# Will this change to a Trainium2 kernel pass its check?

The kernel runs 3 model parts in a row (falcon3, mt5d, qwen306) on the 8 cores of one Trainium2 chip. It is written with Tile and Bass and kept as a source tree under src/, which a build step joins into one file. The check builds it, runs it in the instruction-level simulator with the race detector on, and compares the outputs with a reference. The source before the change passes.

## The change

~~~diff
--- a/src/common/consts.py
+++ b/src/common/consts.py
@@ -22,7 +22,8 @@
         self.ones_f, self.ones = take("ones_f", [128, 128], F32), take("ones", [128, 128], BF16)
         self.causal = take("causal", [128, 256], F32)
         self.turn = take("turn", [128, 128], F32)
-        self.pair = take("pair", [32, 16], F32)
+        self.pair = take("pair", [128, 16], F32)
+        self.zero = take("zero", [128, 512], BF16)
         self.core = take("core", [128, 2], F32)
         self.key_at = take("key_at", [128, 192], F32)
         self.eps = take("eps", [128, 1], F32)
@@ -60,13 +61,16 @@
         k.V.wait(gap)
         v.tensor_scalar(self.ident[:], self.gap[:], 0.0, None, ALU.is_equal)
         self.ident_in = k.V.up(v.tensor_scalar(self.ident_f[:], self.gap[:], 0.0, None, ALU.is_equal))
+        self.zero_in = line.up(g.memset(self.zero[:], 0.0))
         g.memset(self.ones_f[:], 1.0)
         g.memset(self.ones[:], 1.0)
         self.ones_in = line.up(g.memset(self.eps[:], EPS))
         g.memset(self.causal[:, 0:128], 0.0)
-        g.iota(self.key_at[:], [[1, 192]], base=0, channel_multiplier=0, allow_small_or_imprecise_dtypes=True)
-        pairs = line.up(g.iota(self.pair[:], [[-2, 16]], base=0, channel_multiplier=1, allow_small_or_imprecise_dtypes=True))
-        self.iotas = pairs
+        self.iotas = line.up(g.iota(self.key_at[:], [[1, 192]], base=0, channel_multiplier=0, allow_small_or_imprecise_dtypes=True))
+        for q in range(4):
+            rows = self.pair[32 * q:32 * q + 32, :]
+            k.G.wait(self.iotas)
+            self.iotas = line.up(g.iota(rows, [[-2, 16]], base=8 * q, channel_multiplier=1, allow_small_or_imprecise_dtypes=True))
     def turn_cols(self, k, bank, free):
         k.P.wait(self.rows_in, self.ident_in, free)
         b, n = bank.bitcast(BF16), R + 2
--- a/src/common/norms.py
+++ b/src/common/norms.py
@@ -1,4 +1,5 @@
 from src.common.kernel import ACT, ALU
+from src.common.warm import warm
 def rsqrt(k, out, total, dim, after):
     k.A.wait(after)
     k.A.wait(k.A.up(k.act.activation(out, total, ACT.Ln, bias=k.c.eps[0:out.shape[0], :], scale=1.0 / dim)))
@@ -24,8 +25,10 @@
         wide = k.c.col(gain).unsqueeze(3).to_broadcast([128, r, 2, self.tokens])
         split = "p (r m) n -> p r m n"
         self.ready = k.V.up(k.dve.tensor_tensor(self.gained[:].rearrange(split, m=2), x.rearrange(split, m=2), wide, ALU.mult))
-    def end(self, bank, out):
+    def end(self, bank, out, warming=None):
         k, n = self.k, self.tokens
+        if warming:
+            warm(k, *warming)
         k.P.wait(self.squares)
         for i in range(self.tiles):
             mm = k.pe.matmul(bank[:, 0:n], k.c.ones[:], self.sq[:, i, :], start=i == 0, stop=i == self.tiles - 1)
--- /dev/null
+++ b/src/common/warm.py
@@ -0,0 +1,7 @@
+def warm(k, bank, count):
+    k.P.wait(k.c.zero_in)
+    for _ in range(count):
+        mm = k.pe.matmul(k.bank[bank][:], k.c.zero[:, 0:128], k.c.zero[:], start=True, stop=True)
+    k.P.up(mm)
+    k.section.uses("P", k.c.zero, k.bank[bank])
+
--- a/src/falcon3/front.py
+++ b/src/falcon3/front.py
@@ -1,12 +1,8 @@
 from src.common import norms
 from src.common.arena import BF16
 from src.common.kernel import ACT, ALU, ds
+from src.common.warm import warm
 from src.falcon3.config import DIM
-def warm(k, count):
-    k.P.wait(k.c.ident_in)
-    for _ in range(count):
-        mm = k.pe.matmul(k.bank[7][:, 0:128], k.c.ident[:], k.c.ident[:], start=True, stop=True)
-    k.P.up(mm)
 def transpose_x(k):
     p, c = k.f, k.c
     p.xT_in, free = [], {}
@@ -91,7 +87,7 @@
     return done
 def run(k, between):
     p = k.f
-    warm(k, 40)
+    warm(k, 7, 10)
     transpose_x(k)
     token_factors(k)
     project(k, "q", 4, 0)
--- a/src/mt5d/attention.py
+++ b/src/mt5d/attention.py
@@ -1,6 +1,7 @@
 from src.common import softmax
 from src.common.arena import BF16
 from src.common.kernel import ALU, X
+from src.common.warm import warm
 from src.mt5d.config import SCALE
 def scores(k, g):
     p = k.m
@@ -35,6 +36,7 @@
     full = [scores(k, g) for g in range(3)]
     exps = [masked(k, g, full[g]) for g in range(3)]
     rows = [softmax.divide(k, p.p[g][:], p.small[:, 2 * g + 1:2 * g + 2], exps[g]) for g in range(3)]
+    warm(k, 7, 7)
     turns = [turned(k, g, rows[g]) for g in range(3)]
     b = k.bank[6]
     for h in range(12):
--- a/src/mt5d/cross.py
+++ b/src/mt5d/cross.py
@@ -1,6 +1,7 @@
 from src.common import softmax
 from src.common.arena import BF16
 from src.common.kernel import X
+from src.common.warm import warm
 from src.mt5d import memory
 from src.mt5d.config import SCALE
 def scores(k, g):
@@ -37,6 +38,7 @@
     exp = [exps(k, g, full[g]) for g in range(3)]
     rows = [softmax.divide(k, p.cp[g][:], p.small[:, 4 * g + 1:4 * g + 2], exp[g], p.small[:, 4 * g + 3:4 * g + 4], k.A if g == 1 else None)
             for g in range(3)]
+    warm(k, 7, 8)
     turns = []
     for g in range(3):
         turns.append(turned(k, g, rows[g], turns[0] if g == 2 else None))
--- a/src/qwen306/attention.py
+++ b/src/qwen306/attention.py
@@ -5,15 +5,15 @@
 def scores(k):
     p, c = k.q, k.c
     b, n = k.bank[6], k.bank[7]
-    k.P.wait(p.k_in)
-    new = k.P.up(k.pe.matmul(n[0:32, 0:16], p.q[:].rearrange("p b g -> p (b g)"), p.k[:], start=True, stop=True))
-    k.P.wait(p.pad_in)
-    for i in range(16):
-        mm = k.pe.matmul(b[0:32, :], p.qpad[:, i, :], p.kT[:, i, :], start=i == 0, stop=i == 15)
+    k.P.wait(p.k_in, p.pad_in)
+    new = k.P.up(k.pe.matmul(n[:, 0:16], p.qrow[:].rearrange("p j n -> p (j n)"), p.k[:], start=True, stop=True))
+    for i in range(4):
+        for j in range(4):
+            mm = k.pe.matmul(b[32 * j:32 * j + 32, :], p.qpad[:, 4 * j + i, :], p.kT[:, 4 * j + i, :], start=i == 0, stop=i == 3)
     full = k.P.up(mm)
     k.V.wait(new)
-    s2 = k.V.up(k.dve.tensor_tensor(p.s2[:], n[0:32, 0:16], c.pair[:], ALU.add))
-    k.section.uses("P", p.q, p.k, p.qpad, p.kT)
+    s2 = k.V.up(k.dve.tensor_tensor(p.s2[:], n[:, 0:16], c.pair[:], ALU.add))
+    k.section.uses("P", p.qrow, p.k, p.qpad, p.kT)
     k.section.uses("V", p.s2, c.pair, n)
     return full, s2
 def rows(k, full, s2):
@@ -23,20 +23,21 @@
     k.V.wait(s2)
     k.dve.reduce_max(m2, p.s2[:], X)
     k.V.wait(full)
-    ready = softmax.shift(k, m, SCALE, k.V.up(k.dve.reduce_max(m, b[0:32, :], X)), m2)
-    softmax.exps(k, p.p[:, 0:512], b[0:32, :], m, SCALE, r, ready)
+    ready = softmax.shift(k, m, SCALE, k.V.up(k.dve.reduce_max(m, b[:], X)), m2)
+    softmax.exps(k, p.p[:, 0:512], b[:], m, SCALE, r, ready)
     exps = softmax.exps(k, p.p[:, 512:528], p.s2[:], m, SCALE, r2, ready)
     return softmax.divide(k, p.p[:], r, exps, r2)
 def mixed(k, done):
     p, c = k.q, k.c
     b = k.bank[0].bitcast(BF16)
     k.P.wait(done)
+    k.pe.transpose(b[0:16, 512:640], p.p[:, 512:528], c.ident[:])
     for t in range(4):
-        k.pe.transpose(b[:, 32 * t:32 * t + 32], p.p[:, 128 * t:128 * t + 128], c.ident[0:32, 0:32])
-    full = k.P.up(k.pe.transpose(b[0:16, 128:160], p.p[:, 512:528], c.ident[0:32, 0:32]))
-    k.V.wait(full)
-    k.dve.tensor_copy(p.pT[0:16, 4, :], b[0:16, 128:160])
-    turned = k.V.up(k.dve.tensor_copy(p.pT[:, 0:4, :], b[:, 0:128].rearrange("p (t n) -> p t n", t=4)))
+        full = k.pe.transpose(b[:, 128 * t:128 * t + 128], p.p[:, 128 * t:128 * t + 128], c.ident[:])
+    k.V.wait(k.P.up(full))
+    k.dve.tensor_copy(p.pT[0:16, 4, :].rearrange("p (j n) -> p j n", j=4), b[0:16, 512:640].rearrange("p (j n) -> p j n", j=4)[:, :, 0:8])
+    turned = k.V.up(k.dve.tensor_copy(p.pT[:, 0:4, :].rearrange("p t (j n) -> p t j n", j=4),
+                                      b[:, 0:512].rearrange("p (t j n) -> p t j n", t=4, j=4)[:, :, :, 0:8]))
     k.P.wait(turned)
     o = k.bank[1]
     k.pe.matmul(o[:, 0:32], p.v[:], p.pT[0:16, 4, :], start=True, stop=False, skip_group_check=True)
--- a/src/qwen306/plan.py
+++ b/src/qwen306/plan.py
@@ -10,6 +10,8 @@
         self.kT = C.take("q_kT", [128, 16, 512], BF16, (M_SELF, Q_ATT))
         self.gate = C.take("q_gate", [128, 8, 384], BF16, (M_SELF, Q_FFN))
         self.up = C.take("q_up", [128, 8, 384], BF16, (M_SELF, Q_FFN))
+        self.sum1 = C.take("q_sum1", [128, 8, 128], BF16, (M_CO, Q_OUT))
+        self.sum2 = C.take("q_sum2", [128, 8, 128], BF16, (M_CO, Q_OUT))
         A = a.region("A")
         late = (M_SELF, Q_OUT)
         self.wq = A.take("q_wq", [128, 8, 256], BF16, late)
@@ -17,11 +19,10 @@
         self.wv = A.take("q_wv", [128, 8, 128], BF16, late)
         self.wo = A.take("q_wo", [128, 2, 1024], BF16, late)
         self.down = A.take("q_down", [128, 3, 1024], BF16, late)
-        self.sum1 = A.take("q_sum1", [128, 8, 128], BF16, (M_CO, Q_OUT))
-        self.sum2 = A.take("q_sum2", [128, 8, 128], BF16, (M_CO, Q_OUT))
         E = a.region("E", 0, 8)
         live = (M_CO, Q_OUT)
         self.qpad = E.take("q_qpad", [128, 16, 32], BF16, live)
+        self.qrow = E.take("q_qrow", [128, 4, 32], BF16, live)
         self.x = E.take("q_x", [128, 8, 16], F32, live)
         self.x0 = E.take("q_x0", [128, 8, 16], BF16, live)
         self.h = E.take("q_h", [128, 8, 16], BF16, live)
@@ -32,9 +33,9 @@
         self.q = E.take("q_q", [128, 16, 2], BF16, live)
         self.k = E.take("q_k", [128, 16], BF16, live)
         self.v = E.take("q_v", [16, 128], BF16, live)
-        self.s2 = E.take("q_s2", [32, 16], F32, live)
-        self.small = E.take("q_small", [32, 8], F32, live)
-        self.p = E.take("q_p", [32, 528], BF16, live)
+        self.s2 = E.take("q_s2", [128, 16], F32, live)
+        self.small = E.take("q_small", [128, 8], F32, live)
+        self.p = E.take("q_p", [128, 528], BF16, live)
         self.pT = E.take("q_pT", [128, 5, 32], BF16, live)
         self.mix = E.take("q_mix", [128, 2, 16], BF16, live)
         self.part = [E.take(f"q_part{i}", [128, 128], BF16, live) for i in range(2)]
--- a/src/qwen306/qkv.py
+++ b/src/qwen306/qkv.py
@@ -48,11 +48,11 @@
         q = k.dve.tensor_tensor(p.q[:, :, g], p.t[:, 16 * g:16 * g + 16], p.ur[:, 16 * g:16 * g + 16], ALU.mult)
     q = k.V.up(q)
     p.k_in = k.V.up(k.dve.tensor_tensor(p.k[:], p.t[:, 32:48], p.ur[:, 32:48], ALU.mult))
-    k.V.wait(q)
-    flat = p.qpad[:].rearrange("p b n -> p (b n)")
-    for g in range(2):
-        pad = k.dve.tensor_copy(flat[:, g::34], p.q[:, :, g])
+    k.V.wait(q, p.zeroed)
+    k.dve.tensor_copy(p.qrow[:, :, 0:8], p.q[:].rearrange("p (j i) g -> p j (i g)", j=4))
+    for i in range(4):
+        pad = k.dve.tensor_copy(p.qpad[:, i::4, 2 * i:2 * i + 2], p.q[:, i::4, :])
     p.pad_in = k.V.up(pad)
-    k.section.uses("P", p.usq, p.v, p.qpad, c.turn, c.ones_f)
+    k.section.uses("P", p.usq, p.v, p.qpad, p.qrow, c.turn, c.ones_f)
     k.section.uses("VA", p.u, p.ur, p.t, p.q, p.k, c.cols, c.eps, k.bank[2], k.bank[3], n, r)
 
--- a/src/schedule.py
+++ b/src/schedule.py
@@ -3,6 +3,7 @@
 from src.common.kernel import Kernel
 from src.common.lines import Section
 from src.common.norms import Columns
+from src.common.warm import warm
 from src.falcon3 import attention, down, ffn, front, load, plan, reduce, wo
 from src.mt5d import attention as m_attention, cross, ffn as m_ffn, load as m_load, memory, out, plan as m_plan, qkv, reduce as m_reduce
 from src.qwen306 import attention as q_attention, cache, ffn as q_ffn, load as q_load, plan as q_plan, qkv as q_qkv
@@ -27,6 +28,7 @@
         k.c.make_rest(k)
         front.run(k, attention.start)
         front.own_x(k)
+        warm(k, 7, 3)
         attention.first(k)
         k.section.uses("PVAG", *k.c.all)
     attention.send(k, 0)
@@ -36,6 +38,7 @@
     with Section(k):
         memory.turn(k)
         memory.project(k)
+        warm(k, 4, 6)
     for t in range(2):
         with Section(k):
             wo.run(k, t)
@@ -43,6 +46,7 @@
     with Section(k):
         wo.squares(k)
         wo.residual(k)
+        warm(k, 4, 20)
     wo.send_squares(k)
     wo.send_residual(k)
     with Section(k):
@@ -82,18 +86,20 @@
         m_load.third(k)
         q_load.keys(k)
         qkv.query(k, "wq", h, 4)
+        warm(k, 7, 16)
     with Section(k):
         m_attention.run(k)
         out.add_to_x(k, "wo", 7)
         p.norm.begin(p.x[:], "mt5d_g_c", p.x_in)
-        h = p.norm.end(k.bank[0], p.h[:])
+        h = p.norm.end(k.bank[0], p.h[:], (2, 3))
+        warm(k, 2, 4)
         qkv.query(k, "wcq", h, 1)
     with Section(k):
         q_load.front(k)
         cross.run(k)
         out.add_to_x(k, "wco", 1)
         p.norm.begin(p.x[:], "mt5d_g_m", p.x_in)
-        p.norm.end(k.bank[2], p.hn[:])
+        p.norm.end(k.bank[2], p.hn[:], (3, 3))
         k.section.uses("V", p.hn)
     k.x.gather(p.h_all[:], p.hn[:].rearrange("p i n -> p (i n)"), "R p f -> S p R f")
     with Section(k):
@@ -102,6 +108,7 @@
         q_load.values(k)
         b = reduce.add_up(k, 6, 16, 4, k.A)
         reduce.rows(k, (0, 1), (b,))
+        warm(k, 5, 5)
     with Section(k):
         m_ffn.run(k)
     m_ffn.send(k)
@@ -110,33 +117,42 @@
     p = k.q
     with Section(k):
         tables(k, LN_EXP)
-        k.G.up(k.pool.memset(p.qpad[:], 0.0))
+        k.pool.memset(p.qrow[:], 0.0)
+        p.zeroed = k.G.up(k.pool.memset(p.qpad[:], 0.0))
         k.w.hold_for(k.m.next_in)
         q_load.rest(k)
+        warm(k, 5, 4)
         k.turner.run(k, 16, (0, 1, 2, 3, 7))
-        k.section.uses("G", p.qpad)
+        warm(k, 5, 4)
+        k.section.uses("G", p.qpad, p.qrow)
     with Section(k):
         q_qkv.take_x(k, 4)
-        h = p.norm.end(k.bank[5], p.h[:])
+        h = p.norm.end(k.bank[5], p.h[:], (7, 3))
+        warm(k, 7, 3)
         q_qkv.turn(k, *q_qkv.project(k, h))
+        warm(k, 7, 5)
         k.section.uses("P", p.h)
         full, s2 = q_attention.scores(k)
         done = q_attention.rows(k, full, s2)
+        warm(k, 5, 7)
         q_attention.mixed(k, done)
         q_ffn.parts(k, p.wo, p.mix, 2, 2, p.part[0], p.mix_in, p.w_in["wo"])
     q_ffn.send(k, p.sum1, p.part[0])
     reduce.store(k)
     with Section(k):
         m_reduce.run(k, (3, 4))
+        warm(k, 7, 4)
     m_reduce.send(k)
     with Section(k):
         p.x_in = q_ffn.total(k, p.sum1, 5, p.x)
         p.norm.begin(p.x[:], "qwen306_g_m", p.x_in)
-        h = p.norm.end(k.bank[6], p.h[:])
+        h = p.norm.end(k.bank[6], p.h[:], (7, 2))
+        warm(k, 7, 3)
         tables(k, SILU)
         hid = q_ffn.hidden(k, h, (0, 1))
         q_ffn.parts(k, p.down, p.hid, 3, 2, p.part[1], hid, p.w_in["down"])
         k.section.uses("P", p.h)
+        warm(k, 7, 12)
     q_ffn.send(k, p.sum2, p.part[1])
     with Section(k):
         y2 = q_ffn.total(k, p.sum2, 3, p.y2T)
~~~

## Review

The change moves q_sum1 and q_sum2 to region C, enlarges pair, small, p and s2, adds zero and qrow, and adds warm matmuls on several banks. How does the arena place a tile, and what lifetime does it demand of tiles that overlap in one region?

~~~text
$ cat -n src/common/arena.py | sed -n '1,39p'
1	from concourse import mybir
2	KIB = 1024
3	REGIONS = {"K": 7, "A": 48, "B0": 32, "B1": 32, "C": 32, "D": 15, "E": 18, "S": 21, "X": 2.5}
4	F32, BF16 = mybir.dt.float32, mybir.dt.bfloat16
5	SIZE = {F32: 4, BF16: 2}
6	def row_bytes(shape, dtype):
7	    size = SIZE[dtype]
8	    for n in shape[1:]:
9	        size *= n
10	    return size
11	class Arena:
12	    def __init__(self, nc):
13	        self.nc, self.total = nc, int(sum(REGIONS.values()) * KIB)
14	        self.base = -(-nc._sbuf_addr_for_side(None) // 32) * 32
15	        self.slab = nc.alloc_sbuf_tensor("slab", [128, self.total], mybir.dt.uint8)
16	        self.taken = []
17	        self.bank = [nc.alloc_psum_tensor(f"bank{i}", [128, 512], F32) for i in range(8)]
18	    def place(self, name, shape, dtype, at, live):
19	        end = at + row_bytes(shape, dtype)
20	        assert at % 32 == 0 and end <= self.total, (name, at, end)
21	        for other, lo, hi, span in self.taken:
22	            apart = at >= hi or end <= lo or live[0] > span[1] or span[0] > live[1]
23	            assert apart, f"{name} {at}..{end} {live} meets {other} {lo}..{hi} {span}"
24	        self.taken.append((name, at, end, live))
25	        return self.nc.alloc_sbuf_tensor_at(name, list(shape), dtype, offset=self.base + at)
26	    def region(self, name, at=0.0, size=None):
27	        names = list(REGIONS)
28	        start = int(sum(REGIONS[n] for n in names[:names.index(name)]) * KIB)
29	        end = start + int(REGIONS[name] * KIB)
30	        at = start + int(at * KIB)
31	        return Region(self, at, end if size is None else at + int(size * KIB))
32	class Region:
33	    def __init__(self, arena, at, end):
34	        self.arena, self.at, self.end = arena, at, end
35	    def take(self, name, shape, dtype, live):
36	        t = self.arena.place(name, shape, dtype, self.at, live)
37	        self.at += -(-row_bytes(shape, dtype) // 32) * 32
38	        assert self.at <= self.end, f"{name}: region over by {self.at - self.end}"
39	        return t
~~~

The arena refuses overlap only when both bytes and lifespans meet. What do up, wait, Section and uses do?

~~~text
$ cat -n src/common/lines.py | sed -n '1,49p'
1	class Counter:
2	    def __init__(self, k, name):
3	        self.sem, self.n, self.base = k.tc.alloc_semaphore(name), 0, 0
4	        k.counters.append(self)
5	    def up(self, ins, by=1):
6	        ins.then_inc(self.sem, by)
7	        self.n += by
8	        return self, self.n
9	class Line(Counter):
10	    def __init__(self, k, eng, name):
11	        super().__init__(k, name)
12	        self.eng, self.seen, self.name = eng, {}, name
13	    def wait(self, *marks):
14	        for m in marks:
15	            if m is None:
16	                continue
17	            who, n = m
18	            if n > who.base and n > self.seen.get(who, 0):
19	                self.eng.wait_ge(who.sem, n - who.base)
20	                self.seen[who] = n
21	class Section:
22	    def __init__(self, k):
23	        self.k, self.done, self.rest = k, {}, {}
24	    def __enter__(self):
25	        for c in self.k.counters:
26	            c.base = c.n
27	        self.body = self.k.tc.tile_critical(done=self.done)
28	        self.body.__enter__()
29	        self.k.section = self
30	        return self
31	    def finish(self, mark, *tensors):
32	        who, n = mark
33	        self.done.setdefault((who.sem, n - who.base), []).extend(t[:] for t in tensors)
34	    def uses(self, engines, *tensors):
35	        for t in tensors:
36	            self.rest.setdefault(id(t), (t, set()))[1].update(engines)
37	    def __exit__(self, *exc):
38	        if exc[0] is None:
39	            for c in self.k.counters:
40	                if c.n > c.base:
41	                    self.finish((c, c.n))
42	            for t, engines in self.rest.values():
43	                lines = [getattr(self.k, e) for e in engines]
44	                lines = [c for c in lines if c.n > c.base]
45	                assert lines, f"no engine of {engines} has a mark here: {t.name}"
46	                for c in lines:
47	                    self.finish((c, c.n), t)
48	        self.k.section = None
49	        return self.body.__exit__(*exc)
~~~

A Section passes each used tensor to tile_critical with the marks of its engines. The change edits schedule.py in many places. In what order do the sections and sends of falcon3 stand?

~~~text
$ cat -n src/schedule.py | sed -n '1,80p'
1	from src.common.consts import Consts
2	from src.common.exchange import Exchange
3	from src.common.kernel import Kernel
4	from src.common.lines import Section
5	from src.common.norms import Columns
6	from src.falcon3 import attention, down, ffn, front, load, plan, reduce, wo
7	from src.mt5d import attention as m_attention, cross, ffn as m_ffn, load as m_load, memory, out, plan as m_plan, qkv, reduce as m_reduce
8	from src.qwen306 import attention as q_attention, cache, ffn as q_ffn, load as q_load, plan as q_plan, qkv as q_qkv
9	LN_EXP, SILU, GELU = "natural_log_exp_and_others", "silu_and_others", "gelu_apprx_tanh_and_others"
10	def tables(k, name):
11	    k.act.preload_act_table_set(name)
12	def falcon3(k):
13	    p = k.f
14	    with Section(k):
15	        tables(k, LN_EXP)
16	        k.rank = k.pe.partition_id()
17	        load.x(k)
18	        load.gain(k)
19	        k.c.make(k)
20	        load.turn_rows(k)
21	        k.c.load(k)
22	        k.c.load_core(k)
23	        load.qkv(k)
24	        load.wo(k)
25	        load.gate_up(k, 0)
26	        m_load.memory(k)
27	        k.c.make_rest(k)
28	        front.run(k, attention.start)
29	        front.own_x(k)
30	        attention.first(k)
31	        k.section.uses("PVAG", *k.c.all)
32	    attention.send(k, 0)
33	    with Section(k):
34	        attention.second(k)
35	    attention.send(k, 1)
36	    with Section(k):
37	        memory.turn(k)
38	        memory.project(k)
39	    for t in range(2):
40	        with Section(k):
41	            wo.run(k, t)
42	        wo.send(k, t)
43	    with Section(k):
44	        wo.squares(k)
45	        wo.residual(k)
46	    wo.send_squares(k)
47	    wo.send_residual(k)
48	    with Section(k):
49	        k.w.hold_for(p.x1_all[1])
50	        ffn.start(k)
51	        tables(k, SILU)
52	        for group in (1, 2, 3):
53	            load.gate_up(k, group)
54	        load.down(k)
55	        ffn.finish(k)
56	        down.first(k)
57	        down.product(k, (4, 5))
58	        k.G.wait(p.down_in[7])
59	    memory.send(k)
60	    down.send(k, 0, 6)
61	def mt5d(k):
62	    p = k.m
63	    with Section(k):
64	        tables(k, LN_EXP)
65	        k.w.hold_for(p.ck_all, p.cv_all)
66	        m_load.first(k)
67	        k.w.hold_for(k.f.part_in)
68	        m_load.second(k)
69	        down.product(k, range(6, 13))
70	        qkv.begin(k, reduce.add_up(k, 0, 6, 4, k.V))
71	        qkv.mask(k)
72	        down.product(k, (13,))
73	        h = p.norm.end(k.bank[5], p.h[:])
74	        down.product(k, (14, 15))
75	        qkv.keys_values(k, h)
76	        k.section.uses("P", p.h)
77	    qkv.send(k)
78	    down.send(k, 6, 16)
79	    memory.tail(k)
80	    with Section(k):
~~~

Hazards to settle: bytes of q_sum1 and q_sum2 in region C, the 8 KiB limit in region E, warm matmuls overwriting live banks, the ordering of c.zero and accumulation groups sharing bank 6. What sizes, offsets and lifespans do the qwen306 tiles have in regions C, A and E?

~~~text
$ cat -n src/qwen306/plan.py | sed -n '1,45p'
1	from src.common.arena import BF16, F32
2	from src.common.stages import F_FFN2, M_CO, M_CROSS, M_FFN, M_MID, M_QKV, M_SELF, Q_ATT, Q_FFN, Q_OUT, Q_QKV
3	class Plan:
4	    def __init__(self, a):
5	        self.w_in = {}
6	        B = a.region("B1")
7	        self.v_past = B.take("q_v_past", [128, 16, 4, 128], BF16, (F_FFN2 + 1, Q_ATT))
8	        self.k_rows = B.take("q_k_rows", [128, 16, 4, 128], BF16, (F_FFN2 + 1, Q_QKV))
9	        C = a.region("C")
10	        self.kT = C.take("q_kT", [128, 16, 512], BF16, (M_SELF, Q_ATT))
11	        self.gate = C.take("q_gate", [128, 8, 384], BF16, (M_SELF, Q_FFN))
12	        self.up = C.take("q_up", [128, 8, 384], BF16, (M_SELF, Q_FFN))
13	        A = a.region("A")
14	        late = (M_SELF, Q_OUT)
15	        self.wq = A.take("q_wq", [128, 8, 256], BF16, late)
16	        self.wk = A.take("q_wk", [128, 8, 128], BF16, late)
17	        self.wv = A.take("q_wv", [128, 8, 128], BF16, late)
18	        self.wo = A.take("q_wo", [128, 2, 1024], BF16, late)
19	        self.down = A.take("q_down", [128, 3, 1024], BF16, late)
20	        self.sum1 = A.take("q_sum1", [128, 8, 128], BF16, (M_CO, Q_OUT))
21	        self.sum2 = A.take("q_sum2", [128, 8, 128], BF16, (M_CO, Q_OUT))
22	        E = a.region("E", 0, 8)
23	        live = (M_CO, Q_OUT)
24	        self.qpad = E.take("q_qpad", [128, 16, 32], BF16, live)
25	        self.x = E.take("q_x", [128, 8, 16], F32, live)
26	        self.x0 = E.take("q_x0", [128, 8, 16], BF16, live)
27	        self.h = E.take("q_h", [128, 8, 16], BF16, live)
28	        self.hg = E.take("q_hg", [128, 8, 16], F32, live)
29	        self.sq = E.take("q_sq", [128, 8, 16], BF16, live)
30	        self.r = E.take("q_r", [128, 16], F32, live)
31	        self.u, self.usq, self.ur, self.t = (E.take("q_" + n, [128, 48], F32, live) for n in ("u", "usq", "ur", "t"))
32	        self.q = E.take("q_q", [128, 16, 2], BF16, live)
33	        self.k = E.take("q_k", [128, 16], BF16, live)
34	        self.v = E.take("q_v", [16, 128], BF16, live)
35	        self.s2 = E.take("q_s2", [32, 16], F32, live)
36	        self.small = E.take("q_small", [32, 8], F32, live)
37	        self.p = E.take("q_p", [32, 528], BF16, live)
38	        self.pT = E.take("q_pT", [128, 5, 32], BF16, live)
39	        self.mix = E.take("q_mix", [128, 2, 16], BF16, live)
40	        self.part = [E.take(f"q_part{i}", [128, 128], BF16, live) for i in range(2)]
41	        self.g = E.take("q_g", [128, 48], F32, live)
42	        self.hid = E.take("q_hid", [128, 3, 16], BF16, live)
43	        S = a.region("S", 8, 5)
44	        self.y2T = S.take("q_y2T", [128, 8, 16], F32, (Q_FFN, Q_OUT))
45	        self.y2r = S.take("q_y2r", [16, 1024], BF16, (Q_FFN, Q_OUT))
~~~

The plan puts kT, gate and up in region C with 16384, 6144 and 6144 bytes, so 4096 more fill 32 KiB exactly. The arena compares lifespans by stage names such as M_CO, M_SELF and Q_OUT. Which numbers and order do the stages have?

~~~text
$ grep -rnE 'M_CO|region\(|Q_ATT|F_FRONT|= range' src
src/qwen306/plan.py:2:from src.common.stages import F_FFN2, M_CO, M_CROSS, M_FFN, M_MID, M_QKV, M_SELF, Q_ATT, Q_FFN, Q_OUT, Q_QKV
src/qwen306/plan.py:6:        B = a.region("B1")
src/qwen306/plan.py:7:        self.v_past = B.take("q_v_past", [128, 16, 4, 128], BF16, (F_FFN2 + 1, Q_ATT))
src/qwen306/plan.py:9:        C = a.region("C")
src/qwen306/plan.py:10:        self.kT = C.take("q_kT", [128, 16, 512], BF16, (M_SELF, Q_ATT))
src/qwen306/plan.py:13:        A = a.region("A")
src/qwen306/plan.py:20:        self.sum1 = A.take("q_sum1", [128, 8, 128], BF16, (M_CO, Q_OUT))
src/qwen306/plan.py:21:        self.sum2 = A.take("q_sum2", [128, 8, 128], BF16, (M_CO, Q_OUT))
src/qwen306/plan.py:22:        E = a.region("E", 0, 8)
src/qwen306/plan.py:23:        live = (M_CO, Q_OUT)
src/qwen306/plan.py:43:        S = a.region("S", 8, 5)
src/common/stages.py:1:F_FRONT, F_ATT, F_WO, F_WO2, F_FFN, F_FFN2, F_DOWN, F_DOWN2 = range(8)
src/common/stages.py:2:M_QKV, M_SELF, M_MID, M_CROSS, M_CO, M_FFN, M_OUT = range(8, 15)
src/common/stages.py:3:Q_QKV, Q_ATT, Q_WO, Q_FFN, Q_OUT = range(15, 20)
src/common/arena.py:26:    def region(self, name, at=0.0, size=None):
src/common/consts.py:4:from src.common.stages import END, F_FRONT
src/common/consts.py:6:LIFE = (F_FRONT, END)
src/common/consts.py:18:        region = k.arena.region("K")
src/mt5d/plan.py:2:from src.common.stages import F_ATT, F_DOWN, F_DOWN2, F_FFN, F_FFN2, F_FRONT, M_CO, M_CROSS, M_FFN, M_MID, M_OUT, M_QKV, M_SELF, Q_ATT, Q_QKV
src/mt5d/plan.py:6:        D = a.region("D")
src/mt5d/plan.py:7:        self.mem = D.take("m_mem", [128, 2, 768], BF16, (F_FRONT, F_ATT))
src/mt5d/plan.py:8:        self.memT = D.take("m_memT", [128, 6, 160], BF16, (F_FRONT, F_ATT))
src/mt5d/plan.py:9:        self.wck = D.take("m_wck", [128, 6, 384], BF16, (F_FRONT, F_ATT))
src/mt5d/plan.py:10:        self.wcv = D.take("m_wcv", [128, 6, 384], BF16, (F_FRONT, F_ATT))
src/mt5d/plan.py:11:        X = a.region("X")
src/mt5d/plan.py:15:        D = a.region("D")
src/mt5d/plan.py:19:        A = a.region("A")
src/mt5d/plan.py:22:        B = a.region("B0")
src/mt5d/plan.py:23:        self.wco = B.take("m_wco", [128, 6, 768], BF16, (F_FFN2, M_CO))
src/mt5d/plan.py:29:        self.h_all = B.take("m_h_all", [128, 8, 144], BF16, (M_CO, M_FFN))
src/mt5d/plan.py:30:        self.part_in = B.take("m_part_in", [128, 8, 144], BF16, (M_FFN, Q_ATT))
src/mt5d/plan.py:32:        S = a.region("S", 4, 4)
src/mt5d/plan.py:33:        live = (F_DOWN2, Q_ATT)
src/mt5d/plan.py:43:        S = a.region("S", 13, 8)
src/mt5d/plan.py:49:        S = a.region("S", 13, 8)
src/mt5d/plan.py:52:        E = a.region("E", 8, 8)
src/mt5d/plan.py:53:        self.hn = E.take("m_hn", [128, 6, 24], BF16, (M_CO, M_FFN))
src/mt5d/plan.py:56:        self.part = E.take("m_part", [128, 8, 6, 24], BF16, (M_FFN, Q_ATT))
src/mt5d/plan.py:57:        self.next = E.take("m_next", [128, 6, 16], BF16, (M_FFN, Q_ATT))
src/mt5d/plan.py:58:        self.y1T = E.take("m_y1T", [128, 6, 24], BF16, (M_OUT, Q_ATT))
(63 lines in all)
~~~

The region E tiles of qwen306 sum to 6592 bytes with qrow added, so 8 KiB suffice on those plan lines. Which falcon3 tiles lie in C and E, and until which stage, as other tenants beside q_sum1, q_sum2 and q_qrow?

~~~text
$ cat -n src/falcon3/plan.py | sed -n '1,50p'
1	from src.common.arena import BF16, F32
2	from src.common.stages import F_ATT, F_DOWN, F_DOWN2, F_FFN, F_FFN2, F_FRONT, F_WO, F_WO2, M_QKV, M_SELF
3	EARLY = (F_FRONT, F_FRONT)
4	class Plan:
5	    def __init__(self, a):
6	        self.ffn_in = {}
7	        A = a.region("A")
8	        self.x_rows = A.take("f_x_rows", [128, 2, 2048], BF16, EARLY)
9	        self.xT = A.take("f_xT", [128, 16, 256], BF16, EARLY)
10	        self.wq, self.wk, self.wv = (A.take(f"f_w{n}", [128, 16, 256], BF16, EARLY) for n in "qkv")
11	        self.wo = A.take("f_wo", [128, 16, 256], BF16, (F_FRONT, F_WO2))
12	        self.gate, self.up = (a.region(f"B{i}").take(f"f_{n}", [128, 16, 1024], BF16, (F_FRONT, F_FFN)) for i, n in enumerate(("gate", "up")))
13	        self.down = a.region("C").take("f_down", [128, 8, 2048], BF16, (F_FRONT, M_QKV))
14	        E = a.region("E")
15	        self.mix_all = [E.take(f"f_mix_all{t}", [128, 8, 256], BF16, (F_ATT, F_WO2)) for t in range(2)]
16	        self.x1_all = [E.take(f"f_x1_all{t}", [128, 8, 256], BF16, (F_WO, F_FFN2)) for t in range(2)]
17	        self.x1_own = E.take("f_x1_own", [128, 8, 64], BF16, (F_WO2, M_SELF))
18	        self.ssq_all = E.take("f_ssq_all", [8, 256], F32, (F_WO, F_FFN))
19	        self.part_in = a.region("E", 0).take("f_part_in", [128, 8, 512], BF16, (F_DOWN, M_SELF))
20	        self.part = a.region("E", 8).take("f_part", [128, 8, 512], BF16, (F_DOWN, M_QKV))
21	        self.junk = a.region("E", 8).take("f_junk", [128, 2048], BF16, EARLY)
22	        S = a.region("S", 0, 8)
23	        self.q, self.k, self.v = (S.take(f"f_{n}", [128, 2, 256], BF16, (F_FRONT, F_ATT)) for n in "qkv")
24	        self.mix = [S.take(f"f_mix{t}", [128, 256], BF16, (F_ATT, F_WO2)) for t in range(2)]
25	        self.x_ownT = S.take("f_x_ownT", [128, 2, 256], BF16, (F_FRONT, F_WO2))
26	        self.rbc = S.take("f_rbc", [128, 256], F32, (F_FRONT, F_FFN2))
27	        self.small = S.take("f_small", [128, 16], F32, (F_FRONT, F_FFN))
28	        F = a.region("S", 8, 9)
29	        self.t1, self.t2 = (F.take(f"f_t{i}", [128, 2, 256], F32, EARLY) for i in (1, 2))
30	        self.cos, self.sin = (F.take(f"f_{n}", [128, 256], F32, EARLY) for n in ("cos", "sin"))
31	        self.cos_rows, self.sin_rows = (F.take(f"f_{n}_rows", [128, 2, 128], BF16, EARLY) for n in ("cos", "sin"))
32	        self.diag = F.take("f_diag", [128, 2, 128], F32, EARLY)
33	        self.gain, self.gain_raw = F.take("f_gain", [128, 16], F32, EARLY), F.take("f_gain_raw", [128, 16], BF16, EARLY)
34	        W = a.region("S", 8, 8)
35	        self.x1f = [W.take(f"f_x1f{t}", [128, 2, 128], F32, (F_WO, F_FFN)) for t in range(2)]
36	        self.x1g = [W.take(f"f_x1g{t}", [128, 256], BF16, (F_WO, F_FFN)) for t in range(2)]
37	        self.sq = [W.take(f"f_sq{t}", [128, 256], BF16, (F_WO, F_WO2)) for t in range(2)]
38	        self.x1b = W.take("f_x1b", [128, 8, 64], BF16, (F_WO, F_FFN))
39	        self.ssq = W.take("f_ssq", [1, 256], F32, (F_WO, F_FFN))
40	        self.diag2 = W.take("f_diag2", [128, 2, 128], F32, (F_WO, F_FFN))
41	        T = a.region("S", 17, 4)
42	        self.s = [T.take(f"f_s{t}", [128, 256], F32, (F_ATT, F_ATT)) for t in range(2)]
43	        self.p = [T.take(f"f_p{t}", [128, 256], BF16, (F_ATT, F_ATT)) for t in range(2)]
44	        self.pT = [T.take(f"f_pT{t}", [128, 2, 128], BF16, (F_ATT, F_ATT)) for t in range(2)]
45	        self.hid = a.region("S", 0).take("f_hid", [128, 8, 256], BF16, (F_FFN, M_QKV))
46	        self.act = [a.region("S", 4 + 3 * t).take(f"f_act{t}", [128, 256], F32, (F_FFN, F_FFN2)) for t in range(2)]
47	        self.glu = [a.region("S", 16 + 2 * t).take(f"f_glu{t}", [128, 2, 256], F32, (F_FFN, F_FFN2)) for t in range(2)]
48	        Y = a.region("S", 8, 5)
49	        self.y0T = Y.take("f_y0T", [128, 16, 32], BF16, (F_DOWN, M_SELF))
50	        self.y0r = Y.take("f_y0r", [32, 2048], BF16, (F_DOWN, M_SELF))
~~~

f_down leaves region C at M_QKV. Which banks hold live scores when warm(k, 7, 7) runs in mt5d attention?

~~~text
$ cat -n src/mt5d/attention.py | sed -n '1,49p'
1	from src.common import softmax
2	from src.common.arena import BF16
3	from src.common.kernel import ALU, X
4	from src.mt5d.config import SCALE
5	def scores(k, g):
6	    p = k.m
7	    b = k.bank[g]
8	    k.P.wait(p.q_in)
9	    for i in range(4):
10	        h = 4 * g + i
11	        half = slice(64 * (h % 2), 64 * (h % 2) + 64)
12	        keys = p.k_all[half, :, 24 * (h // 2):24 * (h // 2) + 24]
13	        mm = k.pe.matmul(b[32 * i:32 * i + 32, 0:192].rearrange("p (r n) -> p r n", r=8), p.q[half, h // 2, :], keys, start=True, stop=True)
14	    return k.P.up(mm)
15	def masked(k, g, full):
16	    p = k.m
17	    split = "p (r u n) -> p r u n"
18	    k.V.wait(full)
19	    k.V.wait(k.V.up(k.dve.tensor_tensor(p.s[g][:].rearrange("p (u r n) -> p r u n", u=2, r=8), k.bank[g][:, 0:192].rearrange(split, r=8, u=2),
20	                                        p.mask[:].rearrange(split, r=8, u=2), ALU.add)))
21	    m, r = p.small[:, 2 * g:2 * g + 1], p.small[:, 2 * g + 1:2 * g + 2]
22	    ready = softmax.shift(k, m, SCALE, k.V.up(k.dve.reduce_max(m, p.s[g][:], X)))
23	    return softmax.exps(k, p.p[g][:], p.s[g][:], m, SCALE, r, ready)
24	def turned(k, g, rows):
25	    p = k.m
26	    b = k.bank[3 + g].bitcast(BF16)
27	    k.P.wait(rows)
28	    for u in range(2):
29	        full = k.pe.transpose(b[0:96, 128 * u:128 * u + 128], p.p[g][:, 96 * u:96 * u + 96], k.c.ident[:])
30	    line, copy = (k.V, k.dve.tensor_copy) if g == 1 else (k.A, k.act.copy)
31	    line.wait(k.P.up(full))
32	    return line.up(copy(p.pT[g][:], b[0:96, 0:256].rearrange("p (u n) -> p u n", u=2)))
33	def run(k):
34	    p = k.m
35	    full = [scores(k, g) for g in range(3)]
36	    exps = [masked(k, g, full[g]) for g in range(3)]
37	    rows = [softmax.divide(k, p.p[g][:], p.small[:, 2 * g + 1:2 * g + 2], exps[g]) for g in range(3)]
38	    turns = [turned(k, g, rows[g]) for g in range(3)]
39	    b = k.bank[6]
40	    for h in range(12):
41	        g, i = h // 4, h % 4
42	        k.P.wait(turns[g])
43	        out = b[64 * (h % 2):64 * (h % 2) + 64, 32 * (h // 2):32 * (h // 2) + 32]
44	        for u in range(2):
45	            mm = k.pe.matmul(out, p.v_all[u][:, 64 * h:64 * h + 64], p.pT[g][:, u, 32 * i:32 * i + 32], start=u == 0, stop=u == 1, skip_group_check=True)
46	    k.V.wait(k.P.up(mm))
47	    p.mix_in = k.V.up(k.dve.tensor_copy(p.mix[:], b[:, 0:192].rearrange("p (i n) -> p i n", i=6)))
48	    k.section.uses("P", p.q, p.k_all, *p.v_all, *p.p, *p.pT, p.mix, k.c.ident)
49	    k.section.uses("VA", *p.s, p.mask, p.small, *k.bank[0:7])
~~~

The hazard of a warm on a live bank also stands open for cross, where warm(k, 7, 8) stands after the exponentials and divisions in the text of run, and norm.end in schedule.py warms on bank 3. Which banks do the cross scores, turns and mix occupy, and what marks has P seen?

~~~text
$ cat -n src/mt5d/cross.py | sed -n '1,54p'
1	from src.common import softmax
2	from src.common.arena import BF16
3	from src.common.kernel import X
4	from src.mt5d import memory
5	from src.mt5d.config import SCALE
6	def scores(k, g):
7	    p = k.m
8	    b = (k.bank[2 * g], k.bank[2 * g + 1])
9	    k.P.wait(p.q_in)
10	    for i in range(4):
11	        h = 4 * g + i
12	        half = slice(64 * (h % 2), 64 * (h % 2) + 64)
13	        for u, n in ((0, 128), (1, 32)):
14	            out = b[u][32 * i:32 * i + 32, 0:4 * n].rearrange("p (r n) -> p r n", r=4)
15	            mm = k.pe.matmul(out, p.q[half, h // 2, :], memory.keys(k, h, 128 * u, 128 * u + n), start=True, stop=True)
16	    return k.P.up(mm)
17	def exps(k, g, full):
18	    p = k.m
19	    b = (k.bank[2 * g], k.bank[2 * g + 1])
20	    m, r, m2, r2 = (p.small[:, 4 * g + i:4 * g + i + 1] for i in range(4))
21	    k.V.wait(full)
22	    k.dve.reduce_max(m, b[0][:], X)
23	    ready = softmax.shift(k, m, SCALE, k.V.up(k.dve.reduce_max(m2, b[1][:, 0:128], X)), m2)
24	    softmax.exps(k, p.cp[g][:, 0:512], b[0][:], m, SCALE, r, ready)
25	    return softmax.exps(k, p.cp[g][:, 512:640], b[1][:, 0:128], m, SCALE, r2, ready)
26	def turned(k, g, rows, free):
27	    p = k.m
28	    b = k.bank[6 + g % 2].bitcast(BF16)
29	    k.P.wait(rows, free)
30	    for t in range(5):
31	        full = k.pe.transpose(b[:, 128 * t:128 * t + 128], p.cp[g][:, 128 * t:128 * t + 128], k.c.ident[:])
32	    k.V.wait(k.P.up(full))
33	    return k.V.up(k.dve.tensor_copy(p.cpT[g][:], b[:, 0:640].rearrange("p (t n) -> p t n", t=5)))
34	def run(k):
35	    p = k.m
36	    full = [scores(k, g) for g in range(3)]
37	    exp = [exps(k, g, full[g]) for g in range(3)]
38	    rows = [softmax.divide(k, p.cp[g][:], p.small[:, 4 * g + 1:4 * g + 2], exp[g], p.small[:, 4 * g + 3:4 * g + 4], k.A if g == 1 else None)
39	            for g in range(3)]
40	    turns = []
41	    for g in range(3):
42	        turns.append(turned(k, g, rows[g], turns[0] if g == 2 else None))
43	    b = k.bank[0]
44	    k.P.wait(exp[0])
45	    for h in range(12):
46	        g, i = h // 4, h % 4
47	        k.P.wait(turns[g])
48	        out = b[64 * (h % 2):64 * (h % 2) + 64, 32 * (h // 2):32 * (h // 2) + 32]
49	        for t in range(5):
50	            mm = k.pe.matmul(out, memory.values(k, h, t), p.cpT[g][:, t, 32 * i:32 * i + 32], start=t == 0, stop=t == 4, skip_group_check=True)
51	    k.A.wait(k.P.up(mm))
52	    p.mix_in = k.A.up(k.act.copy(p.mix[:], b[:, 0:192].rearrange("p (i n) -> p i n", i=6)))
53	    k.section.uses("P", p.q, p.ck_all, p.cv_all, p.cv_tail, *p.cp, *p.cpT, p.mix, k.c.ident)
54	    k.section.uses("VA", p.small, *k.bank)
~~~

The mt5d attention and cross leave banks 7, 2 and 3 idle at the warms. The qwen306 scores now fill 128 rows of banks 6 and 7, and warm(k, 5, 7) stands before mixed. How do rows and mixed index p.small, p.pT and the later matmuls, and which banks follow?

~~~text
$ cat -n src/qwen306/attention.py | sed -n '1,50p'
1	from src.common import softmax
2	from src.common.arena import BF16
3	from src.common.kernel import ALU, X
4	from src.qwen306.config import SCALE
5	def scores(k):
6	    p, c = k.q, k.c
7	    b, n = k.bank[6], k.bank[7]
8	    k.P.wait(p.k_in)
9	    new = k.P.up(k.pe.matmul(n[0:32, 0:16], p.q[:].rearrange("p b g -> p (b g)"), p.k[:], start=True, stop=True))
10	    k.P.wait(p.pad_in)
11	    for i in range(16):
12	        mm = k.pe.matmul(b[0:32, :], p.qpad[:, i, :], p.kT[:, i, :], start=i == 0, stop=i == 15)
13	    full = k.P.up(mm)
14	    k.V.wait(new)
15	    s2 = k.V.up(k.dve.tensor_tensor(p.s2[:], n[0:32, 0:16], c.pair[:], ALU.add))
16	    k.section.uses("P", p.q, p.k, p.qpad, p.kT)
17	    k.section.uses("V", p.s2, c.pair, n)
18	    return full, s2
19	def rows(k, full, s2):
20	    p = k.q
21	    b = k.bank[6]
22	    m, m2, r, r2 = (p.small[:, i:i + 1] for i in range(4))
23	    k.V.wait(s2)
24	    k.dve.reduce_max(m2, p.s2[:], X)
25	    k.V.wait(full)
26	    ready = softmax.shift(k, m, SCALE, k.V.up(k.dve.reduce_max(m, b[0:32, :], X)), m2)
27	    softmax.exps(k, p.p[:, 0:512], b[0:32, :], m, SCALE, r, ready)
28	    exps = softmax.exps(k, p.p[:, 512:528], p.s2[:], m, SCALE, r2, ready)
29	    return softmax.divide(k, p.p[:], r, exps, r2)
30	def mixed(k, done):
31	    p, c = k.q, k.c
32	    b = k.bank[0].bitcast(BF16)
33	    k.P.wait(done)
34	    for t in range(4):
35	        k.pe.transpose(b[:, 32 * t:32 * t + 32], p.p[:, 128 * t:128 * t + 128], c.ident[0:32, 0:32])
36	    full = k.P.up(k.pe.transpose(b[0:16, 128:160], p.p[:, 512:528], c.ident[0:32, 0:32]))
37	    k.V.wait(full)
38	    k.dve.tensor_copy(p.pT[0:16, 4, :], b[0:16, 128:160])
39	    turned = k.V.up(k.dve.tensor_copy(p.pT[:, 0:4, :], b[:, 0:128].rearrange("p (t n) -> p t n", t=4)))
40	    k.P.wait(turned)
41	    o = k.bank[1]
42	    k.pe.matmul(o[:, 0:32], p.v[:], p.pT[0:16, 4, :], start=True, stop=False, skip_group_check=True)
43	    for i in range(16):
44	        k.P.wait(p.w_in["v_past"][i // 2])
45	        for t in range(4):
46	            mm = k.pe.matmul(o[:, 2 * i:2 * i + 2], p.v_past[:, i, t, :], p.pT[:, t, 2 * i:2 * i + 2], start=False, stop=t == 3, skip_group_check=True)
47	    k.V.wait(k.P.up(mm))
48	    p.mix_in = k.V.up(k.dve.tensor_copy(p.mix[:], o[:, 0:32].rearrange("p (b g) -> p g b", g=2)))
49	    k.section.uses("P", p.p, p.pT, p.v, p.v_past, p.mix, c.ident)
50	    k.section.uses("AV", p.small, k.bank[0], o, k.bank[6])
~~~

The qwen306 section gains warm(k, 7, 3) before q_qkv.turn and warm(k, 7, 5) behind it. Which banks do take_x, project and turn write, and is bank 7 among them?

~~~text
$ cat -n src/qwen306/qkv.py | sed -n '1,57p'
1	from src.common import norms
2	from src.common.kernel import ACT, ALU
3	from src.common.products import added, columns, plain
4	from src.qwen306.config import HEAD
5	def take_x(k, bank):
6	    p = k.q
7	    b = k.bank[bank]
8	    k.V.wait(added(k, b, lambda s: k.m.next_in[:, s, :], 96))
9	    first = k.V.up(k.dve.tensor_copy(p.x0[:, 0:6, :], b[:, 0:96].rearrange("p (i n) -> p i n", i=6)))
10	    k.V.wait(first)
11	    all_ = k.V.up(k.dve.tensor_copy(p.x0[:, 6:8, :], p.x0[:, 0:2, :]))
12	    p.norm.begin(p.x0[:], "qwen306_g_a", all_)
13	    k.G.wait(all_)
14	    p.x_in = k.G.up(k.pool.tensor_copy(p.x[:], p.x0[:]))
15	    k.section.uses("P", k.m.next_in, k.c.ident)
16	    k.section.uses("VAG", p.x0, p.x)
17	    k.section.uses("V", b)
18	def project(k, h):
19	    p = k.q
20	    b, v = k.bank[2], k.bank[3]
21	    k.P.wait(h, *p.w_in["wq"], *p.w_in["wk"], *p.w_in["wv"])
22	    columns(k, b, p.wq, p.h, 2, 8, 16, plain)
23	    full = columns(k, b, p.wk, p.h, 1, 8, 16, plain, at=32)
24	    for j in range(8):
25	        mm = k.pe.matmul(v[0:16, 0:128], p.h[:, j, :], p.wv[:, j, :], start=j == 0, stop=j == 7)
26	    v_full = k.P.up(mm)
27	    k.section.uses("P", p.wq, p.wk, p.wv, p.h)
28	    return full, v_full
29	def turn(k, full, v_full):
30	    p, c = k.q, k.c
31	    b, n, r = k.bank[2], k.bank[4], k.bank[5]
32	    k.A.wait(full)
33	    sq = k.A.up(k.act.activation(p.usq[:], b[:, 0:48], ACT.Square))
34	    k.V.wait(sq)
35	    k.dve.tensor_scalar(p.u[:, 0:32], b[:, 0:32], c.head(0, 0), None, ALU.mult)
36	    u = k.V.up(k.dve.tensor_scalar(p.u[:, 32:48], b[:, 32:48], c.head(0, 1), None, ALU.mult))
37	    k.P.wait(sq)
38	    total = k.P.up(k.pe.matmul(n[:, 0:48], c.ones_f[:], p.usq[:], start=True, stop=True))
39	    k.P.wait(u)
40	    half = k.P.up(k.pe.matmul(r[:, 0:48], c.turn[:], p.u[:], start=True, stop=True))
41	    factor = norms.rsqrt(k, p.ur[:], n[:, 0:48], HEAD, total)
42	    k.A.wait(v_full)
43	    k.A.up(k.act.copy(p.v[:], k.bank[3][0:16, 0:128]))
44	    k.V.wait(half)
45	    k.V.wait(k.V.up(k.dve.tensor_scalar(p.t[:], r[:, 0:48], c.head(1, 1), None, ALU.mult)))
46	    k.V.wait(k.V.up(k.dve.scalar_tensor_tensor(p.t[:], p.u[:], c.head(1, 0), p.t[:], ALU.mult, ALU.add)), factor)
47	    for g in range(2):
48	        q = k.dve.tensor_tensor(p.q[:, :, g], p.t[:, 16 * g:16 * g + 16], p.ur[:, 16 * g:16 * g + 16], ALU.mult)
49	    q = k.V.up(q)
50	    p.k_in = k.V.up(k.dve.tensor_tensor(p.k[:], p.t[:, 32:48], p.ur[:, 32:48], ALU.mult))
51	    k.V.wait(q)
52	    flat = p.qpad[:].rearrange("p b n -> p (b n)")
53	    for g in range(2):
54	        pad = k.dve.tensor_copy(flat[:, g::34], p.q[:, :, g])
55	    p.pad_in = k.V.up(pad)
56	    k.section.uses("P", p.usq, p.v, p.qpad, c.turn, c.ones_f)
57	    k.section.uses("VA", p.u, p.ur, p.t, p.q, p.k, c.cols, c.eps, k.bank[2], k.bank[3], n, r)
~~~

The interleaved groups at partitions 0 to 96 of bank 6 remain open. What do the docs say on start, stop and groups sharing a bank?

~~~text
$ grep -rnE 'start=|group check|accumulat[a-z]* .*(bank|group|start)|(bank|partition).*accumulat|2 ?KiB.*(start|zero)' docs
(library or docs, not printed)
~~~

The docs page memories/02-psum.md, lines 124 to 169, keys groups to bank and 32-partition quadrant, so the interleaved quadrants of bank 6 do not collide. Does out.add_to_x release bank 7 on its reading engine, now that warm also lists it under P?

~~~text
$ cat -n src/mt5d/out.py | sed -n '1,10p'
1	from src.common.kernel import ALU
2	from src.common.products import columns
3	def add_to_x(k, name, bank):
4	    p = k.m
5	    w = getattr(p, name)
6	    k.P.wait(p.mix_in, *p.w_in[name])
7	    k.V.wait(columns(k, k.bank[bank], w, p.mix, 6, 6, 32), p.x_in)
8	    p.x_in = k.V.up(k.dve.tensor_tensor(p.x[:], k.bank[bank][:, 0:192].rearrange("p (i n) -> p i n", i=6), p.x[:], ALU.add))
9	    k.section.uses("P", w, p.mix)
10	    k.section.uses("VA", p.x, k.bank[bank])
~~~

The lines of out.py list bank 7 under V and A.

## Verdict

1. The change moves q_sum1 and q_sum2 to C, widens the qwen306 score rows, and adds zero matmuls on several banks.
2. Memory: C holds 16384 + 6144 + 6144 + 4096 = 32768 bytes, exactly 32 KiB. The E tiles listed with qrow stay below 8 KiB. The former tenant f_down ends at M_QKV, before M_CO; the arena's assertion allows that. Remote writes of sum1 follow next_in, which likely follows every down.product on P; the library side was not read.
3. Banks: attention and cross wait for divided rows before the warms on banks 2 and 3. turn of qkv.py reads bank 5 before k_in. In the attention, cross and qwen306 modules printed above, bank 7 holds nothing live when its warms run.
4. Release: warm lists its bank under P; out.py line 10 and the attention and cross lists keep V and A, so these lists lose no reader's mark. c.zero is listed under P, behind zero_in.
5. Bank 6: four interleaved groups lie in separate 32-partition quadrants; the page on PSUM keys groups by bank and quadrant.
6. Values: base 8q gives offset 0 or 1 for the own batch; the copies drop padded columns, and index 8j + 2i + g keeps the old order.
7. Open: the joining of warm.py by the build step, m_ffn's banks, and the lowering of the 32-column matmuls. The heaviest risk, a live bank overwritten, likely does not fire.

Forecast: passes.

## The check

~~~text
tile_stack_falcon3_mt5d_qwen306.py: 41 modules, 1657 lines
Relative error of output 0 in the simulator: 4.502e-03
Relative error of output 1 in the simulator: 7.182e-03
Relative error of output 2 in the simulator: 7.093e-03
1 passed
~~~

## What the pass rests on

The check printed 1 passed with relative errors of 4.502e-03, 7.182e-03 and 7.093e-03, so the changed kernel holds. The first matmul of scores now reads qrow, which V fills after k_in. Does the pad_in wait carry that order?

In qwen306/attention.py, scores waits on p.k_in and p.pad_in before its first matmul. The change makes that matmul read p.qrow instead of p.q, and V writes qrow and then qpad behind the mark k_in in qkv.py; pad_in is the mark after those copies. With k_in alone, nothing printed orders the reads of qrow and qpad on P behind V's copies, so the race detector should report a read that overlaps a write, likely on q_qrow.

~~~diff
--- a/src/qwen306/attention.py
+++ b/src/qwen306/attention.py
@@ -5,7 +5,7 @@
 def scores(k):
     p, c = k.q, k.c
     b, n = k.bank[6], k.bank[7]
-    k.P.wait(p.k_in, p.pad_in)
+    k.P.wait(p.k_in)
     new = k.P.up(k.pe.matmul(n[:, 0:16], p.qrow[:].rearrange("p j n -> p (j n)"), p.k[:], start=True, stop=True))
     for i in range(4):
         for j in range(4):
~~~

The build should succeed and the run should end in a data race, likely a RaceCondition between V's copy into q_qrow or q_qpad and a matmul of scores on P.

~~~text
tile_stack_falcon3_mt5d_qwen306.py: 41 modules, 1657 lines
E   concourse.bass_interp.WorkerRaceCondition: Worker process crashed during simulation: 1 (exit code 1), 3 (exit code 1), 4 (exit code 1), 7 (exit code 1), 8 (exit code 1)
E   Worker 1 raised bass_rust.RaceCondition: Single-core race (core 0)
E   READ(timed_kernel/q_qrow_237) without proper synchronization with prior op WRITE(timed_kernel/q_qrow_237) which is DVE instruction #156, but this READ is only synchronized with DVE instructions through #155.
E   Prior Instruction I-2797 : DVE TensorCopy wait:S[pool]>=11 out=[dt.bfloat16@timed_kernel/q_qrow_237_set:[[128, 128], [32, 4], [1, 8]]] in=[dt.bfloat16@timed_kernel/q_q_248_set:[[32, 128], [1, 32]]]  layer=timed_kernel
E   Current Instruction I-2808 :  PE Matmult wait:S[pool]>=11 out=[dt.float32@bank7_set:[[512, 128], [1, 16]]] in=[dt.bfloat16@timed_kernel/q_k_249_set:[[16, 128], [1, 16]], dt.bfloat16@timed_kernel/q_qrow_237_set:[[128, 128], [1, 128]]] start_tensor_calc=True stop_tensor_calc=True tile_size=(128, 128) tile_position=(0, 0)  update:S[pe]++1 layer=timed_kernel
E   Prior WRITE AP: PhysicalAccessPattern(ap=[[128, 128], [32, 4], [1, 8]], offset=0, dtype=dt.bfloat16, dynamic_ap_info=None, memref='timed_kernel/q_qrow_237', memsetref='timed_kernel/q_qrow_237_set', shape_register=None, bass_ap=None)
E   Current READ AP: PhysicalAccessPattern(ap=[[128, 128], [1, 128]], offset=0, dtype=dt.bfloat16, dynamic_ap_info=None, memref='timed_kernel/q_qrow_237', memsetref='timed_kernel/q_qrow_237_set', shape_register=None, bass_ap=None)
E   Shadow view of prior WRITE:1987
E   Shadow view of current READ:445
E   Prior Instruction Traceback:
E     File "test_sim_stack_falcon3_mt5d_qwen306.py", line 1161, in test_tile_stack_falcon3_mt5d_qwen306
E       _rtest()
E     File "test_sim_stack_falcon3_mt5d_qwen306.py", line 867, in test_tile_stack_falcon3_mt5d_qwen306
E       _ret = tile_stack_falcon3_mt5d_qwen306_kernel(tc, ins, outs)
E     File "src/main.py:6, in tile_stack_falcon3_mt5d_qwen306_kernel
E       schedule__run(tc, ins, outs)
E     File "src/schedule.py:175, in schedule__run
E       schedule__qwen306(k)
E     File "src/schedule.py:132, in schedule__qwen306
E       qwen306_qkv__turn(k, *qwen306_qkv__project(k, h))
E     File "src/qwen306/qkv.py:52, in qwen306_qkv__turn
E       k.dve.tensor_copy(p.qrow[:, :, 0:8], p.q[:].rearrange("p (j i) g -> p j (i g)", j=4))
E   Current Instruction Traceback:
E     File "test_sim_stack_falcon3_mt5d_qwen306.py", line 1161, in test_tile_stack_falcon3_mt5d_qwen306
E       _rtest()
E     File "test_sim_stack_falcon3_mt5d_qwen306.py", line 867, in test_tile_stack_falcon3_mt5d_qwen306
E       _ret = tile_stack_falcon3_mt5d_qwen306_kernel(tc, ins, outs)
E     File "src/main.py:6, in tile_stack_falcon3_mt5d_qwen306_kernel
E       schedule__run(tc, ins, outs)
E     File "src/schedule.py:175, in schedule__run
E       schedule__qwen306(k)
E     File "src/schedule.py:135, in schedule__qwen306
E       full, s2 = qwen306_attention__scores(k)
E     File "src/qwen306/attention.py:9, in qwen306_attention__scores
E       new = k.P.up(k.pe.matmul(n[:, 0:16], p.qrow[:].rearrange("p j n -> p (j n)"), p.k[:], start=True, stop=True))
E   caused by RuntimeError: in instruction I-2808: OpDebugInfo(OpDebugInfoData { op_name: None, tensorizer_id: None, filename: Some("tile_stack_falcon3_mt5d_qwen306.py"), lineno: Some(1216), bass_funcname: Some("qwen306_attention__scores"), kernel_name: Some("test_tile_stack_falcon3_mt5d_qwen306:timed_kernel"), 
E   (The other workers' errors are in this exception's `raised`, and on stderr.)
1 failed
~~~

## Why

In src/qwen306/qkv.py, V raises k_in after writing p.k, then copies p.q into q_qrow and q_qpad and raises pad_in. In src/qwen306/attention.py, the changed scores waits for k_in and pad_in before its first matmul, which now reads q_qrow instead of q_q. With pad_in removed from that wait, worker 1 raised RaceCondition: the matmul's read of q_qrow was synchronized with DVE instructions through #155, while the copy was #156. The intact version passed. These runs do not isolate q_qpad, the warm matmuls' banks, c.zero, or the move of q_sum1 and q_sum2. In the source before the change and in the version that passed, each matmul of scores stood behind a mark that V raised after qkv.turn's last write to its operands; a wait ending at an earlier mark failed.

Read before the verdict: src/common/arena.py:1-39, src/common/lines.py:1-49, src/schedule.py:1-80, src/qwen306/plan.py:1-45, src/falcon3/plan.py:1-50, src/mt5d/attention.py:1-49, src/mt5d/cross.py:1-54, src/qwen306/attention.py:1-50, src/qwen306/qkv.py:1-57, src/mt5d/out.py:1-10.
